# Will this change to a Trainium2 kernel pass its check?

The kernel runs 3 model parts in a row (starcoder3, gmlpb, pe) on the 8 cores of one Trainium2 chip. It is written with Tile and Bass and kept as a source tree under src/, which a build step joins into one file. The check builds it, runs it in the instruction-level simulator with the race detector on, and compares the outputs with a reference. The source before the change passes.

## The change

~~~diff
--- a/src/common/root.py
+++ b/src/common/root.py
@@ -1,9 +1,30 @@
-from src.common.exchange import meeting
-from src.common.kern import BF16
-def rows_out(k, name, rows, out, tiles, first=0, stream="late"):
+from concourse import mybir
+from concourse.libnrt import PhysicalAddress, get_dma_mask_from_physical, logical_to_physical_core_id
+from src.common.kern import BF16, CORES, EVERYONE
+def send_to_root(k, out, pieces, stream="late"):
+    with k.tc.collective(replica_groups=EVERYONE, shared_outs=[out], sems=1, stream=stream, entry_for_body_only=True) as cc:
+        for arm in k.tc.SwitchCoreId([mybir.EngineType.Pool]):
+            rank = arm.logical % CORES
+            first = arm.logical - rank
+            places = [logical_to_physical_core_id(first + r, arm.node_id_4) for r in range(CORES)]
+            root = PhysicalAddress.from_phys(places[0], node_id=arm.node_id_4)
+            masks = [get_dma_mask_from_physical(place, places[0]) for place in places]
+            for place_of, rows in pieces:
+                cc.remote_dma(
+                    place_of(rank),
+                    rows,
+                    remote_sem=cc.sems[0],
+                    pid=root.pnc,
+                    routing_id=root.rid,
+                    dma_engine_mask=masks[rank],
+                )
+            if rank == 0:
+                arrivals = sum(bin(mask).count("1") for mask in masks) * len(pieces)
+                cc.wait_inc(cc.sems[0], arrivals, acquire=[out])
+def rows_out(k, name, rows, out, tiles, first=0):
     n, width = len(tiles), rows.shape[-1]
     all_ = k.nc.dram_tensor(name, [n, 8, 16, width], BF16)
-    with meeting(k, [all_[:]], stream) as meet:
-        meet.gather(all_[:], rows.rearrange_multi_partition("(t p) f -> t p f", t=n), "R t p f -> S t R p f")
-    k.sp.dma_start(out=out, in_=all_[:].rearrange("t r p f -> (t r p) f")[:, first:])
+    pieces = [(lambda r, t=t: all_[t, r], rows[16 * t : 16 * t + 16, :]) for t in range(n)]
+    send_to_root(k, all_[:], pieces)
+    k.sp.dma_start(out=out, in_=all_[:].rearrange("t r p f -> (t r p) f")[:, first:], cond=k.pid == 0)
 
~~~

## Review

This look asks where rows_out is called and which streams, names and other collective users exist in src/.

~~~text
$ grep -rnE 'rows_out|meeting\(|collective\(|send_to_root|stream=|SwitchCoreId' src
src/starcoder3/layer.py:22:    with meeting(k, [m[f"sc_h{g}"][:] for g in range(4)] + [m["sc_k_raw"][:], m["sc_v"][:]]) as meet:
src/starcoder3/layer.py:38:    with meeting(k, outs) as meet:
src/starcoder3/layer.py:93:    with meeting(k, [m[f"sc_low_recv{t}"][:] for t in range(TILES)]) as meet:
src/starcoder3/rest.py:4:from src.common.root import rows_out
src/starcoder3/rest.py:26:            with meeting(k, [k.mem[f"sc_high_recv{t}"][:]], "late") as meet:
src/starcoder3/rest.py:47:            rows_out(k, f"y0_high{t}", rows, k.outs[0][128 * t : 128 * t + 128, 512:], [t], 512)
src/pe/layer.py:4:from src.common.root import rows_out
src/pe/layer.py:15:    with meeting(k, [m["pe_h"][:]]) as meet:
src/pe/layer.py:19:    rows_out(k, "y1", m["gm_y"][:], k.outs[1][:, :], range(4))
src/pe/layer.py:25:    with meeting(k, recv + [m["pe_h2"][:]]) as meet:
src/pe/layer.py:37:    with meeting(k, recv) as meet:
src/pe/layer.py:51:    rows_out(k, "y2", m["pe_y"][:], k.outs[2][:, :], range(TILES))
src/common/root.py:3:def rows_out(k, name, rows, out, tiles, first=0, stream="late"):
src/common/root.py:6:    with meeting(k, [all_[:]], stream) as meet:
src/common/exchange.py:20:def meeting(k, outs, stream=None, n=None):
src/common/exchange.py:21:    with k.tc.collective(replica_groups=EVERYONE, shared_outs=outs, sems=n or len(outs), stream=stream) as cc:
src/gmlpb/layer.py:3:from src.common.root import rows_out
src/gmlpb/layer.py:22:    with meeting(k, outs) as meet:
src/gmlpb/layer.py:43:        rows_out(k, "y0_low", m["sc_y0"][:], k.outs[0][:, 0:512], range(5))
~~~

The grep shows four calls of rows_out (starcoder3/rest.py 47, pe/layer.py 19 and 51, gmlpb/layer.py 43) and no use of SwitchCoreId in src/. This look asks how meeting in src/common/exchange.py counts arrivals and passes its streams.

~~~text
$ cat -n src/common/exchange.py | sed -n '1,70p'
1	from contextlib import contextmanager
2	from src.common.kern import EVERYONE
3	class Meeting:
4	    def __init__(self, cc):
5	        self.cc, self.turn = cc, 0
6	    def exchange(self, out, mine, whole=None, **pattern):
7	        sem = self.cc.sems[self.turn]
8	        self.turn += 1
9	        n = self.cc.remote_dma_broadcast_einops(out, mine, remote_sem=sem, **pattern)
10	        self.cc.wait_inc(sem, n, acquire=[out if whole is None else whole])
11	    def gather(self, out, mine, pattern):
12	        self.exchange(out, mine, repeat=pattern)
13	    def scatter(self, out, mine, pattern):
14	        self.exchange(out, mine, rearrange=pattern)
15	    def gather_turned(self, all_, own):
16	        self.gather(all_.rearrange("q c b t -> q c (b t)"), own[:].rearrange("q b t -> q (b t)"), "R q f -> S q R f")
17	    def scatter_rows(self, received, parts):
18	        self.scatter(received, parts, "R (S p) f -> S (R p) f")
19	@contextmanager
20	def meeting(k, outs, stream=None, n=None):
21	    with k.tc.collective(replica_groups=EVERYONE, shared_outs=outs, sems=n or len(outs), stream=stream) as cc:
22	        one = Meeting(cc)
23	        yield one
24	        assert one.turn == (n or len(outs)), "a semaphore of the meeting is not used"
~~~

The grep shows rows_out at src/starcoder3/rest.py line 47 with a one-element tile list. This look asks what the rows handed over there are and what stands around the call.

~~~text
$ cat -n src/starcoder3/rest.py | sed -n '1,60p'
1	from src.common.exchange import meeting
2	from src.common.order import Ring, section
3	from src.common.parts import Parts
4	from src.common.root import rows_out
5	from src.starcoder3 import down
6	from src.starcoder3.config import A, B, COLS, TILES
7	PIECES = COLS - 1
8	class Rest:
9	    def __init__(self, k, gaps):
10	        self.k, self.gaps, self.made, self.sent, self.summed, self.turn = k, gaps, 0, 0, 0, 0
11	    def fill(self, gap):
12	        n = self.gaps[gap]
13	        k, groups = self.k, range(self.made, min(self.made + n, PIECES * TILES))
14	        if not groups:
15	            return self.sums(n)
16	        self.turn += 1
17	        with section(k, f"sc_rest{self.turn}"):
18	            parts = Parts(k, Ring([6, 7]), ("act",))
19	            for g in groups:
20	                down.group(k, parts, g // PIECES, 1 + g % PIECES)
21	            parts.banks.over(k)
22	        self.made = groups.stop
23	    def send(self, most=1):
24	        k, complete = self.k, min(self.made // PIECES, self.sent + most)
25	        for t in range(self.sent, complete):
26	            with meeting(k, [k.mem[f"sc_high_recv{t}"][:]], "late") as meet:
27	                down.send(k, meet, "high", [t])
28	        self.sent = complete
29	    def sums(self, n):
30	        k, last = self.k, PIECES if self.sent < TILES else 2 * PIECES
31	        steps = range(self.summed, min(self.summed + n, last))
32	        if not steps or self.sent < A.n:
33	            return
34	        with section(k, f"sc_sums{self.summed}"):
35	            banks = Ring([6, 7])
36	            for i in steps:
37	                down.high_rows(k, (A, B)[i // PIECES], 1 + i % PIECES, banks, i % 2)
38	            banks.over(k)
39	        self.summed = steps.stop
40	    def output(self, tiles):
41	        k = self.k
42	        for t in tiles:
43	            chunk = A if t < B.first else B
44	            assert self.summed >= PIECES * (1 if chunk is A else 2)
45	            first = 16 * (t - chunk.first)
46	            rows = k.mem[f"sc_x1{chunk.name}"][first : first + 16, :]
47	            rows_out(k, f"y0_high{t}", rows, k.outs[0][128 * t : 128 * t + 128, 512:], [t], 512)
~~~

The grep shows rows_out at src/pe/layer.py lines 19 and 51 with m["gm_y"] and m["pe_y"]. This look asks in what order these stand against the meetings at lines 15, 25 and 37 of the same file.

~~~text
$ cat -n src/pe/layer.py | sed -n '1,60p'
1	from src.common.exchange import meeting
2	from src.common.order import Ring, section
3	from src.common.parts import Parts
4	from src.common.root import rows_out
5	from src.pe import attend, enter, loads, mlp, owned, qkv
6	from src.pe.config import TILES
7	def loads_all(k):
8	    k.stream.send([loads.tables(k), loads.w_qkv(k), loads.weights(k, "o"), loads.biases(k), loads.scales(k)])
9	    k.stream.send([loads.weights(k, "up"), loads.weights(k, "down")])
10	def send_parts(k, meet):
11	    for t in range(TILES):
12	        meet.scatter_rows(k.mem[f"pe_recv{t}"][:], k.mem[f"pe_part{t}"][:])
13	def run(k):
14	    m = k.mem
15	    with meeting(k, [m["pe_h"][:]]) as meet:
16	        enter.norm(k)
17	        meet.gather_turned(m["pe_h"][:], m["pe_h_own"])
18	    k.rest.send(TILES)
19	    rows_out(k, "y1", m["gm_y"][:], k.outs[1][:, :], range(4))
20	    enter.tables(k)
21	    k.rest.fill("pe_h")
22	    qkv.run(k)
23	    attend.run(k)
24	    recv = [m[f"pe_recv{t}"][:] for t in range(TILES)]
25	    with meeting(k, recv + [m["pe_h2"][:]]) as meet:
26	        send_parts(k, meet)
27	        k.rest.fill("pe_parts")
28	        with section(k, "pe_mid"):
29	            sums, turns = Ring([0, 1]), Ring([2, 3])
30	            ready = owned.collect(k, 0, m["pe_x4"], lambda cols: m["gm_y"][0:48, :], sums)
31	            owned.norm(k, ready, turns)
32	            sums.over(k)
33	            turns.over(k)
34	        meet.gather_turned(m["pe_h2"][:], m["pe_h2_own"])
35	        k.rest.fill("pe_h2")
36	    k.rest.output(range(4))
37	    with meeting(k, recv) as meet:
38	        with section(k, "pe_mlp"):
39	            banks, parts = Ring([0, 1, 2, 3]), Parts(k, Ring([4, 5, 6, 7]))
40	            ready = mlp.up(k, banks)
41	            mlp.down(k, parts, ready[-1])
42	            banks.over(k)
43	            parts.banks.over(k)
44	        send_parts(k, meet)
45	    k.rest.output([4])
46	    with section(k, "pe_end"):
47	        sums = Ring([0, 1])
48	        points = owned.collect(k, 1, m["pe_y"], lambda cols: m["pe_x4"][:, cols], sums)
49	        sums.over(k)
50	        k.over(points[-1], "pe_y")
51	    rows_out(k, "y2", m["pe_y"][:], k.outs[2][:, :], range(TILES))
~~~

rest.py 42 to 47 with pe/layer.py 36 puts four late collectives in one loop. The change passes entry_for_body_only to the collective. This look asks in which Python lines of the Tile library entry_for_body_only is set.

~~~text
$ grep -rnE entry_for_body_only lib/concourse
(library or docs, not printed)
~~~

The grep pointed to lib/concourse/tile.py line 2372, in the docstring of the allocation. This look asks how the semaphores of a collective are allocated and handed to the next one.

~~~text
$ cat -n lib/concourse/tile.py | sed -n '2342,2421p'
(library or docs, not printed)
~~~

tile.py lines 2363 to 2369 say that alternate_barrier_sems is to be passed when a body does not tie every core to every other; the changed root.py passes none. Lines 2415 to 2416 call a deferred refusal for the same token. This look asks where that check and the entry narrowing live.

~~~text
$ grep -rnE '_last_checked|refuse_unanswered|unanswered|alternate_barrier_sems|_entry_is_for_its_body_only|ties? every|_entry_here' lib/concourse/tile.py
(library or docs, not printed)
~~~

The grep pointed to tile.py line 619 in the class docstring, to line 763 and to 1382 for the refusal, reached only for an entry that is given. This look asks what the docstring from 600 says of barriers, sends and waits.

~~~text
$ cat -n lib/concourse/tile.py | sed -n '596,675p'
(library or docs, not printed)
~~~

tile.py lines 617 to 627 say that, among collectives sharing barrier semaphores and token, a core holds back signal k+1 until its own receives of collective k have landed; a different stream on these groups is ordered against them only by a ring slot or kept semaphore that both take and by common DMA queues. A sender in root.py without receives has none of that collective to hold its next signal. Another hazard is a count announced in the arm of rank 0 alone. This look asks where wait_inc, remote_dma and SwitchCoreId of the Tile context are defined.

~~~text
$ grep -rnE 'def (wait_inc|remote_dma|SwitchCoreId|collective_wait_slots|remote_dma_broadcast_einops|_announce|switch_core_id)|SwitchCoreId|in_switch_core' lib/concourse/tile.py
(library or docs, not printed)
~~~

An earlier grep pointed to tile.py line 763, inside the docstring of a wait. This look asks which cores a count announced in an arm concerns.

~~~text
$ cat -n lib/concourse/tile.py | sed -n '712,791p'
(library or docs, not printed)
~~~

tile.py lines 756 to 760 say that arms may announce different totals and the join pads the others, so the count in the arm of rank 0 is permitted. The grep pointed to tile.py line 2623 for SwitchCoreId. This look asks what is said there of arms whose totals differ.

~~~text
$ cat -n lib/concourse/tile.py | sed -n '2623,2700p'
(library or docs, not printed)
~~~

tile.py 2645 to 2647 pad the other arms too; the arrival count stays open. What remains is tile.py 2363 to 2367: for bodies that leave cores of a group untied, two sets in turn keep a signal from counting for the barrier just before its own. Does the check report the early ready signal as a semaphore race?

## Verdict

1. The change replaces the all-to-all gather of rows_out (root.py) with sends to core 0 alone. Core 0 alone announces arrivals; stream "late" stays.
2. Before, Meeting.exchange (exchange.py 6 to 10) announced arrivals on every core. tile.py 622 to 623 then hold ready signal k+1 behind the core's own receives of collective k.
3. Now seven cores receive nothing in such a collective, so no arrivals of it hold back their signal k+1. pe/layer.py 36 and rest.py 42 to 47 open four late collectives in succession, with no tying body between them. A different stream on these groups is ordered against them only by a ring slot or kept semaphore that both take and by common DMA queues (tile.py 623 to 627).
4. Main risk: core A passes barrier k and signals k+1 while core B still waits at k for C. A's second increment can stand in for C's. tile.py 2363 to 2367 require alternate_barrier_sems for such bodies; root.py omits it. This hazard likely fires as a semaphore race; the detector's rule was not read.
5. Unequal totals: tile.py 756 to 760 and 2645 to 2647 pad the other arms, so this hazard closes.
6. entry_for_body_only can narrow barriers only between devices (tile.py 2370 to 2374); likely harmless with eight cores.
7. Still open: remote increments per engine against the arrival count, and whether k.pid 0 is the core of places[0]. A wrong count would deadlock or read early; both weigh less.

Forecast: semaphore race.

## The check

~~~text
tile_stack_starcoder3_gmlpb_pe.py: 51 modules, 1706 lines
E   concourse.bass_interp.WorkerRaceCondition: Worker process crashed during simulation: 1 (exit code 1), 2 (exit code 1), 3 (exit code 1), 4 (exit code 1), 5 (exit code 1), 6 (exit code 1), 7 (exit code 1), 8 (exit code 1)
E   Worker 1 raised bass_rust.SemaphoreRace: Pool (I-8209) waits for semaphore $254 monotonic_254 >= 128, which can be met by core 6 (I-8202) (incremented it to 114), core 1 (I-8202) (incremented it to 116), core 4 (I-8202) (incremented it to 118), core 7 (I-8202) (incremented it to 120), core 2 (I-8202) (incremented it to 122), core 5 (I-8202) (incremented it to 124), core 0 (I-8202) (incremented it to 126), core 3 (I-8202) (incremented it to 128) and also by core 5 (I-8202) (incremented it to 124), core 0 (I-8202) (incremented it to 126), core 3 (I-8202) (incremented it to 128), core 1 (I-8782) (incremented it to 130), core 3 (I-8782) (incremented it to 132), core 4 (I-8782) (incremented it to 134), core 5 (I-8782) (incremented it to 136), core 7 (I-8782) (incremented it to 138): on hardware the wait may pass after either.
E   (The other workers' errors are in this exception's `raised`, and on stderr.)
1 failed
~~~

## Finding the cause

The check reported the early ready signal as a SemaphoreRace: Pool instruction I-8209 waits for semaphore $254 >= 128, which three of the I-8202 signals together with I-8782 of five cores can also meet. The earlier grep pointed to tile.py lines 1857 to 1917. This look asks how alternate_barrier_sems makes its keys and whether one stream may hold both kinds.

~~~text
$ cat -n lib/concourse/tile.py | sed -n '1850,1929p'
(library or docs, not printed)
~~~

The earlier grep pointed to tile.py line 1998, a message about a stream used with and without alternate_barrier_sems. This look asks under which condition that message is raised and whether stream "late" with meetings of Rest.send meets it.

~~~text
$ cat -n lib/concourse/tile.py | sed -n '1966,2010p'
(library or docs, not printed)
~~~

The check names I-8209 as the waiter and I-8202 and I-8782 as the signals without source lines. This look asks which source lines of root.py, exchange.py or rest.py check.log gives for these instructions.

~~~text
$ grep -rnE 'I-8209|I-8202|I-8782|root\.py|exchange\.py|rest\.py|SemaphoreRace' check.log
30:bass_rust.SemaphoreRace: Pool (I-8209) waits for semaphore $254 monotonic_254 >= 128, which can be met by core 6 (I-8202) (incremented it to 114), core 1 (I-8202) (incremented it to 116), core 4 (I-8202) (incremented it to 118), core 7 (I-8202) (incremented it to 120), core 2 (I-8202) (incremented it to 122), core 5
44:bass_rust.SemaphoreRace: Pool (I-8205) waits for semaphore $254 monotonic_254 >= 128, which can be met by core 6 (I-8202) (incremented it to 114), core 1 (I-8202) (incremented it to 116), core 4 (I-8202) (incremented it to 118), core 7 (I-8202) (incremented it to 120), core 2 (I-8202) (incremented it to 122), core 5
58:bass_rust.SemaphoreRace: Pool (I-8212) waits for semaphore $254 monotonic_254 >= 128, which can be met by core 2 (I-8202) (incremented it to 114), core 6 (I-8202) (incremented it to 116), core 1 (I-8202) (incremented it to 118), core 4 (I-8202) (incremented it to 120), core 7 (I-8202) (incremented it to 122), core 5
74:bass_rust.SemaphoreRace: core 3 (I-8782) increments semaphore 254:monotonic_254 from 130 to 132 and is ordered neither after Pool (I-8211)'s wait for it >= 128 nor after core 1 (I-8202) (incremented it to 114), core 6 (I-8202) (incremented it to 116), core 4 (I-8202) (incremented it to 118), core 7 (I-8202) (increme
90:bass_rust.SemaphoreRace: core 1 (I-8782) increments semaphore 254:monotonic_254 from 130 to 132 and is ordered neither after Pool (I-8207)'s wait for it >= 128 nor after core 4 (I-8202) (incremented it to 114), core 6 (I-8202) (incremented it to 116), core 1 (I-8202) (incremented it to 118), core 7 (I-8202) (increme
106:bass_rust.SemaphoreRace: core 1 (I-8782) increments semaphore 254:monotonic_254 from 130 to 132 and is ordered neither after Pool (I-8208)'s wait for it >= 128 nor after core 5 (I-8202) (incremented it to 114), core 6 (I-8202) (incremented it to 116), core 1 (I-8202) (incremented it to 118), core 4 (I-8202) (increm
122:bass_rust.SemaphoreRace: core 1 (I-8782) increments semaphore 254:monotonic_254 from 130 to 132 and is ordered neither after Pool (I-8206)'s wait for it >= 128 nor after core 7 (I-8202) (incremented it to 114), core 6 (I-8202) (incremented it to 116), core 1 (I-8202) (incremented it to 118), core 4 (I-8202) (increm
138:bass_rust.SemaphoreRace: core 1 (I-8782) increments semaphore 254:monotonic_254 from 130 to 132 and is ordered neither after Pool (I-8213)'s wait for it >= 128 nor after core 6 (I-8202) (incremented it to 114), core 1 (I-8202) (incremented it to 116), core 4 (I-8202) (incremented it to 118), core 7 (I-8202) (increm
153:E   Worker 1 raised bass_rust.SemaphoreRace: Pool (I-8209) waits for semaphore $254 monotonic_254 >= 128, which can be met by core 6 (I-8202) (incremented it to 114), core 1 (I-8202) (incremented it to 116), core 4 (I-8202) (incremented it to 118), core 7 (I-8202) (incremented it to 120), core 2 (I-8202) (increment
~~~

tile.py 1861 to 1862 and 1892 give alternating collectives their own key with two sets, and 1996 to 2001 refuse mixing only where an entry was asked; root.py gives none. check.log repeats $254 at 128. This look asks where the ids of new barrier semaphores come from.

~~~text
$ grep -rnE '_get_or_alloc_barrier_monotonic_sems|SETS_IN_TURN' lib/concourse/bass.py
(library or docs, not printed)
~~~

The grep pointed to bass.py line 1720 for the allocation of barrier semaphores and to line 1768, which names SETS_IN_TURN. This look asks whether two more sets may be allocated in the middle of the kernel, and from which ids.

~~~text
$ cat -n lib/concourse/bass.py | sed -n '1718,1795p'
(library or docs, not printed)
~~~

bass.py 1723 to 1727 allocate on first use and grow through _grow_monotonic_sems, whose end is line 1718. This look asks which ids that growth takes and whether ordinary semaphores handed out earlier in the kernel could make it stop.

~~~text
$ cat -n lib/concourse/bass.py | sed -n '1672,1719p'
(library or docs, not printed)
~~~

bass.py 1716 to 1718 draw each new barrier semaphore from the next free monotonic one; these lines state no limit, so two further sets likely fit. Does giving send_to_root two barrier sets in turn remove the race on $254, and does the arrival count then hold?

SemaphoreRace names barrier semaphore $254: a Pool wait for 128 is met by eight I-8202 signals or by some of them with I-8782 signals of the following barrier. Each signal adds 2, so one barrier takes 8 x 2 = 16 and 128 is the eighth barrier. send_to_root in root.py sends to core 0 alone, and seven cores await no arrivals. tile.py 622 to 623 hold the next ready signal behind the core's own receives, which those cores lack. A core past barrier 128 signals again while another still waits for a signal. The collective line of send_to_root set it off: it lacks alternate_barrier_sems, which tile.py 2363 to 2367 ask for. With two sets in turn, a ready signal is kept from counting for the barrier just before its own (tile.py 2365 to 2367).

~~~diff
--- a/src/common/root.py
+++ b/src/common/root.py
@@ -2,7 +2,14 @@
 from concourse.libnrt import PhysicalAddress, get_dma_mask_from_physical, logical_to_physical_core_id
 from src.common.kern import BF16, CORES, EVERYONE
 def send_to_root(k, out, pieces, stream="late"):
-    with k.tc.collective(replica_groups=EVERYONE, shared_outs=[out], sems=1, stream=stream, entry_for_body_only=True) as cc:
+    with k.tc.collective(
+        replica_groups=EVERYONE,
+        shared_outs=[out],
+        sems=1,
+        stream=stream,
+        entry_for_body_only=True,
+        alternate_barrier_sems=True,
+    ) as cc:
         for arm in k.tc.SwitchCoreId([mybir.EngineType.Pool]):
             rank = arm.logical % CORES
             first = arm.logical - rank
~~~

The check likely passes: root collectives get two barrier sets of their own, so a ready signal for the next barrier can no longer meet the wait of the present one. The arrival count and the availability of two further semaphores remain the likeliest sources of another failure.

~~~text
tile_stack_starcoder3_gmlpb_pe.py: 51 modules, 1713 lines
Relative error of output 0 in the simulator: 4.863e-03
Relative error of output 1 in the simulator: 7.430e-03
Relative error of output 2 in the simulator: 7.908e-03
1 passed
~~~

## Why

In src/common/root.py the change replaced a gather, whose arrivals every core announced, with sends to the rank 0 core, and only the rank 0 arm calls wait_inc. The seven other cores receive nothing there that could hold back their next ready signal. The first check raised SemaphoreRace on barrier semaphore $254: Pool's wait for 128 could be met by eight I-8202 signals, or by three of them and five I-8782 signals. Adding alternate_barrier_sems=True to that collective, and nothing else, made the check pass. The printed messages do not show which rows_out calls issued these signals.

To carry away: in this kernel, one barrier set for stream "late" held while every core announced arrivals in each of its collectives, failed once core 0 alone did so in those of root.py, and two sets in turn for those of root.py held.

Read before the verdict: src/common/exchange.py:1-70, src/starcoder3/rest.py:1-60, src/pe/layer.py:1-60, lib/concourse/tile.py:2342-2421, lib/concourse/tile.py:596-675, lib/concourse/tile.py:712-791, lib/concourse/tile.py:2623-2700.
